# Will this change to a Trainium2 kernel pass its check?

The kernel runs 3 model parts in a row (fnetl, yuan, dsdec) on the 8 cores of one Trainium2 chip. It is written with Tile and Bass and kept as a source tree under src/, which a build step joins into one file. The check builds it, runs it in the instruction-level simulator with the race detector on, and compares the outputs with a reference. The source before the change passes.

## The change

~~~diff
--- a/src/common/plan.py
+++ b/src/common/plan.py
@@ -149,8 +149,8 @@
     "Y2T": ("W8", 0, (128, 8, 24, 2), bf),
     "SG3": ("W9", 0, (128, 6, 24), bf),
     "GT3": ("W2", 0, (128, 2, 6, 24), f32),
-    "FR0": ("B", 0, (128, 8, 192), bf),
-    "FR1": ("B", 3072, (128, 8, 192), bf),
+    "FR0": ("D", 0, (128, 8, 192), bf),
+    "FR1": ("D", 3072, (128, 8, 192), bf),
     "FS0": ("W9", 576, (128, 8, 24), bf),
     "FS1": ("W9", 960, (128, 8, 24), bf),
     "HID3": ("W9", 1344, (128, 6, 24), bf),
--- a/src/dsdec/loads.py
+++ b/src/dsdec/loads.py
@@ -26,6 +26,6 @@
     src = ins["dsdec_w_o"]
     out[4:4] = [Load("WO3", a["WO3"], a["WO3"][:, h, :], src[128 * h : 128 * h + 128, :]) for h in range(2)]
     wd, src = a["WDN"], ins["dsdec_w_down"]
-    out += [Load(f"WD3:{k // 3}", wd, wd[:, k, :], src[128 * k : 128 * k + 128, :]) for k in range(5)]
-    return out + [Load("WD3:1", wd, wd[: HID - 640, 5, :], src[640:HID, :])]
+    out += [Load("WD3", wd, wd[:, k, :], src[128 * k : 128 * k + 128, :]) for k in range(5)]
+    return out + [Load("WD3", wd, wd[: HID - 640, 5, :], src[640:HID, :])]
 
--- a/src/dsdec/stage_attend.py
+++ b/src/dsdec/stage_attend.py
@@ -91,10 +91,13 @@
                 p, lat = prt[:MINE, t, 32 * b : 32 * b + 32], a["LNB"][:MINE, :]
             ins = nc.tensor.matmul(out, p, lat, start=t == 0, stop=t == TILES)
     return pe.tick(ins)
-def run(kit):
+def run(kit, meanwhile):
     nc, a, pe, act, dve = kit.nc, kit.arena, kit.pe, kit.act, kit.dve
     with kit.section("dsdec_attend") as s:
         kit.stream.feed(until="WU3:3", after=(kit.pool, kit.pool.tick(nc.gpsimd.nop())))
+        for part in range(2):
+            kit.pool.tick(nc.gpsimd.memset(a[f"FR{part}"][:], 0.0))
+        s.ends(kit.pool, *a.get("FR0", "FR1"))
         placed = place_queries(kit, (0, 1))
         new_token.latent_row(kit, 5, 6)
         made = new_token.key_column(kit, 7)
@@ -103,16 +106,12 @@
         s.ends(pe, a["GQ"])
         counts = [scores(kit, half) for half in range(2)]
         s.ends(pe, *a.get(*(f"{name}{b}" for name in ("LATT", "ROTT") for b in range(MINE))))
-        pe.hold(nc.gpsimd, counts[1])
-        kit.pool.chain()
-        for part in range(2):
-            kit.pool.tick(nc.gpsimd.memset(a[f"FR{part}"][:], 0.0))
-        s.ends(kit.pool, *a.get("FR0", "FR1"))
         maximum(kit, 0, counts[0])
         turned = new_token.turned(kit, made, 7, 3)
         maximum(kit, 1, counts[1])
         dve.hold(nc.tensor, turned)
         maximum(kit, 2, new_score(kit))
+        meanwhile(s)
         done, fresh, rate = softmax(kit)
         pe.hold(nc.scalar, context(kit, done, fresh))
         dve.hold(nc.scalar)
--- a/src/dsdec/stage_out.py
+++ b/src/dsdec/stage_out.py
@@ -4,7 +4,6 @@
 def run(kit):
     nc, a, pe, act, dve = kit.nc, kit.arena, kit.pe, kit.act, kit.dve
     with kit.section("dsdec_out") as s:
-        kit.stream.feed(until="WD3:0", after=(kit.pool, kit.pool.tick(nc.gpsimd.nop())))
         turned = a.bank(2, 2 * KC * B, dtype=mybir.dt.bfloat16).rearrange("p (h k t) -> p h k t", h=2, k=KC)
         for head in range(2):
             for k in range(KC):
--- a/src/fnetl/stage_ffn.py
+++ b/src/fnetl/stage_ffn.py
@@ -88,7 +88,7 @@
     with kit.section("fnetl_even_up") as s:
         folds = FoldHalves(kit, ("WK", range(KD)))
         up(kit, EVEN, (4, 5, 6, 7), lambda m: folds.steps(2))
-        kit.stream.feed(until="WQ", after=(pe, 3))
+        kit.stream.feed(until="WV", after=(pe, 2))
         nc.scalar.preload_act_table_set(norm.TABLES)
         s.ends_all(pe, act)
         s.last()
--- a/src/schedule.py
+++ b/src/schedule.py
@@ -90,7 +90,7 @@
     stage_queries.run(kit)
     send(scatter_tokens(a["QS"][:], a["GQ"][:]))
     stage_cache.turn(kit, 1, (1, 2, 3, 6, 7))
-    stage_attend.run(kit)
+    stage_attend.run(kit, lambda s: stage_finish.summed(kit, s, 0))
     kit.tc.no_sync_barrier()
     contexts = [scatter_rows(a["CTX"][32 * b : 32 * b + 16, :], a["GC"][8 * b : 8 * b + 8]) for b in range(3)]
     rows = rows_to_root(kit, 1, a["Y1R"][:], lambda rows: rows.rearrange("t (h f) -> (t h) f", h=2))
@@ -98,6 +98,7 @@
     products = [gather(flat(a[f"OS{h}"]), a[f"GO{h}"][:]) for h in range(2)]
     with kit.exchange.over(*(part.dst for part in (*contexts, *products, rows, *sums))):
         send(*contexts)
+        stage_finish.second(kit)
         stage_out.run(kit)
         kit.exchange.start(*products)
         stage_finish.run(kit)
--- a/src/yuan/attend.py
+++ b/src/yuan/attend.py
@@ -83,25 +83,29 @@
         p.raw(j)
     s.ends(pe, *a.get("GZ", "WK", "WQ"))
     p.scale_tables()
-    for j in range(4):
-        p.product(j)
-    folds.steps(KZ)
+    p.product(0)
+    p.product(1)
+    folds.steps(2)
+    p.product(2)
+    folds.steps(2)
+    p.product(3)
     p.turn(0)
     p.turn(1)
     p.turn_leaves(0, act)
     p.turn_leaves(1, act)
     p.rates(4)
     p.turn(2)
+    folds.steps(2)
     p.turn_leaves(2, act)
-    dve.hold(nc.tensor, p.by_block)
-    act.hold(nc.tensor, p.rates_out)
-    dve.hold(nc.tensor, folds.added[-1])
-    p.values(0)
-    p.values_leave(0, act)
+    folds.steps(2)
     act.hold(nc.tensor, p.turned[1][1])
     dve.hold(nc.tensor, p.products[2])
     heads[0].score()
+    dve.hold(nc.tensor, folds.added[-1])
+    act.hold(nc.tensor, p.rates_out)
+    p.values(0)
     heads[0].maxima()
+    p.values_leave(0, act)
     p.turn(3)
     p.turn_leaves(3, dve)
     heads[0].exponentials()
--- a/src/yuan/stage_finish.py
+++ b/src/yuan/stage_finish.py
@@ -2,14 +2,21 @@
 from src.common import fold
 from src.yuan.config import KZ, ROWS
 ADD = mybir.AluOpType.add
+BANKS = (7, 0)
+def summed(kit, s, part):
+    fold.receive(kit, s, f"IN{part}", BANKS[part], first=True)
+def second(kit):
+    with kit.section("yuan_fold") as s:
+        summed(kit, s, 1)
+        s.last()
+        s.ends(kit.pe, kit.arena["CB"])
+        s.ends_all(kit.pe)
 def run(kit):
     nc, a, pe, act, dve = kit.nc, kit.arena, kit.pe, kit.act, kit.dve
     with kit.section("yuan_finish") as s:
-        y, full = a["Y1T"], [fold.receive(kit, s, f"IN{part}", part, first=True) for part in range(2)]
-        kit.stream.feed(until="WD3:1", after=(pe, 2))
+        y = a["Y1T"]
         for part in range(2):
-            bank = a.bank(part, 320).rearrange("p (m t) -> p m t", m=KZ)
-            pe.hold(nc.vector, full[part])
+            bank = a.bank(BANKS[part], 320).rearrange("p (m t) -> p m t", m=KZ)
             n = dve.tick(nc.vector.tensor_tensor(y[:, :, :, part], bank, a["X2"][:, KZ * part : KZ * part + KZ, :], ADD))
         dve.hold(nc.tensor, n)
         rows = a.bank(2, 1024, rows=2 * ROWS, dtype=mybir.dt.bfloat16)
@@ -17,6 +24,7 @@
             both = y[:, j].rearrange("p t h -> p (t h)")
             ins = nc.tensor.transpose(rows[:, 128 * j : 128 * j + 128], both, a["CB"][:, :128])
         pe.hold(nc.scalar, pe.tick(ins))
+        kit.stream.feed(until="WD3", after=(pe, pe.n))
         act.tick(nc.scalar.copy(a["Y1R"][:], rows))
         s.ends(act, a["Y1R"])
         s.last()
~~~

## Review

The diff moves FR0 and FR1 from region B to region D in src/common/plan.py near line 152. This look at that table asks which other tiles lie in region D at byte offsets 0 to 6143, and which regions the other tiles of the changed stages occupy.

~~~text
$ cat -n src/common/plan.py | sed -n '100,179p'
100	    "GT": ("W2", 0, (128, 2, 2, 320), bf),
101	    "RATE": ("W7", 0, (128, 8, 40), f32),
102	    "SQ2": ("W2", 2560, (128, 16, 40), bf),
103	    "H2T0": ("W2", 3840, (128, 8, 40), bf),
104	    "H2T1": ("W2", 4480, (128, 8, 40), bf),
105	    "HID": ("W6", 0, (128, 6, 320), bf),
106	    "SG": ("W9", 0, (128, 2, 320), bf),
107	    "Y1T": ("W8", 0, (128, 8, 40, 2), bf),
108	    "Y1R": ("W11", 0, (80, 1024), bf),
109	    "XM": ("W11", 0, (128, 16, 24), bf),
110	    "P240": ("W7", 0, (128, 8, 24), bf),
111	    "P241": ("W7", 384, (128, 8, 24), bf),
112	    "WG3": ("A", 0, (128, 16, 684), bf),
113	    "WU3": ("A", 21888, (128, 16, 684), bf),
114	    "LATT0": ("B", 0, (128, 4, 1024), bf),
115	    "LATT1": ("B", 8192, (128, 4, 1024), bf),
116	    "LATT2": ("B", 16384, (128, 4, 1024), bf),
117	    "ROTT0": ("B", 24576, (128, 1024), bf),
118	    "ROTT1": ("B", 26624, (128, 1024), bf),
119	    "ROTT2": ("B", 28672, (128, 1024), bf),
120	    "WQ3": ("D", 0, (128, 16, 384), bf),
121	    "WKV": ("W14", 0, (128, 16, 72), bf),
122	    "LAT0": ("F", 0, (128, 8, 512), bf),
123	    "LAT1": ("F", 8192, (128, 8, 512), bf),
124	    "LAT2": ("F", 16384, (128, 8, 512), bf),
125	    "ROT0": ("F", 24576, (128, 8, 64), bf),
126	    "ROT1": ("F", 25600, (128, 8, 64), bf),
127	    "ROT2": ("F", 26624, (128, 8, 64), bf),
128	    "WUK": ("H", 0, (128, 4, 256), bf),
129	    "WUV": ("H", 2048, (128, 4, 256), bf),
130	    "WUKT": ("B", 30720, (128, 2, 512), bf),
131	    "WO3": ("H", 4096, (128, 2, 2048), bf),
132	    "GX0": ("W2", 0, (128, 8, 192), bf),
133	    "GX1": ("W2", 3072, (128, 8, 192), bf),
134	    "X3T": ("W12", 0, (128, 16, 24), bf),
135	    "GO0": ("OUT", 0, (128, 8, 192), bf),
136	    "GO1": ("OUT", 3072, (128, 8, 192), bf),
137	    "SQQ": ("W9", 0, (128, 16, 24), bf),
138	    "HQ0": ("W9", 768, (128, 8, 24), bf),
139	    "HQ1": ("W9", 1152, (128, 8, 24), bf),
140	    "X4": ("W1", 0, (128, 16, 24), f32),
141	    "DR": ("W2", 0, (128, 576), f32),
142	    "SQ3": ("W2", 2560, (128, 16, 24), bf),
143	    "H3T": ("W2", 3840, (128, 16, 24), bf),
144	    "PR": ("W6", 0, (128, 1040), bf),
145	    "PRT": ("W6", 2080, (128, 9, 96), bf),
146	    "CTX": ("W6", 3808, (128, 512), bf),
147	    "OS0": ("W7", 0, (128, 8, 24), bf),
148	    "OS1": ("W7", 384, (128, 8, 24), bf),
149	    "Y2T": ("W8", 0, (128, 8, 24, 2), bf),
150	    "SG3": ("W9", 0, (128, 6, 24), bf),
151	    "GT3": ("W2", 0, (128, 2, 6, 24), f32),
152	    "FR0": ("B", 0, (128, 8, 192), bf),
153	    "FR1": ("B", 3072, (128, 8, 192), bf),
154	    "FS0": ("W9", 576, (128, 8, 24), bf),
155	    "FS1": ("W9", 960, (128, 8, 24), bf),
156	    "HID3": ("W9", 1344, (128, 6, 24), bf),
157	    "Y2R0": ("W11", 0, (48, 512), bf),
158	    "Y2R1": ("W11", 2048, (48, 512), bf),
159	    "QS": ("OUT", 0, (24, 1224), bf),
160	    "GQ": ("OUT", 2464, (24, 1224), bf),
161	    "KT": ("W13", 0, (128, 3), bf),
162	    "GC": ("OUT", 6144, (24, 2, 512), bf),
163	    "GCT": ("W13", 1152, (128, 2, 4, 24), bf),
164	    "QB": ("W13", 1536, (128, 4, 24), bf),
165	    "MX3": ("W13", 1728, (128, 2, 24), bf),
166	    "LNT": ("W13", 1824, (128, 5, 3), bf),
167	    "PD": ("W13", 1856, (128, 3), bf),
168	    "LNB": ("W13", 64, (3, 512), bf),
169	}
~~~

The last lines show WQ3 at region D offset 0, and FR0 at 0 with FR1 at 3072 in the changed plan, so FR0 and FR1 may meet WQ3. WDN was not among those lines. This read of the upper part asks for the other D tiles, and the places of WDN, IN0, IN1 and X2.

~~~text
$ cat -n src/common/plan.py | sed -n '21,99p'
21	    "W13": 1920,
22	    "W14": 2304,
23	}
24	PLACES = {
25	    "CB": ("K", 0, (128, 444), bf),
26	    "ONES_B": ("K", 1280, (128, 128), bf),
27	    "IDF": ("K", 1536, (128, 128), f32),
28	    "VECB": ("K", 2048, (128, 108), bf),
29	    "YGA": ("K", 2272, (128, 16), f32),
30	    "EPS": ("K", 2336, (128, 1), f32),
31	    "TURN3": ("K", 2368, (128, 2), bf),
32	    "COS2": ("K", 2400, (128, 320), bf),
33	    "SIN2": ("K", 3040, (128, 320), bf),
34	    "M3": ("K", 3680, (128, 128), bf),
35	    "STAT": ("K", 4064, (128, 64), f32),
36	    "LNR": ("K", 4320, (128, 160), f32),
37	    "GCR": ("K", 4960, (3, 512), bf),
38	    "QP": ("K", 5984, (128, 5, 3, 32), bf),
39	    "IMW": ("K", 6944, (128, 2, 128), bf),
40	    "MASKS": ("K", 7488, (128, 3), f32),
41	    "X": ("A", 0, (128, 5, 512), bf),
42	    "CD": ("A", 5120, (128, 4, 1024), bf),
43	    "SD": ("A", 13312, (128, 4, 1024), bf),
44	    "CT": ("A", 21504, (80, 2, 2, 640), bf),
45	    "X1R": ("C", 0, (128, 2, 8, 40), f32),
46	    "CTT": ("A", 26624, (128, 5, 320), bf),
47	    "PT": ("A", 29824, (128, 4, 2, 160), bf),
48	    "XH": ("A", 32384, (80, 2, 512), bf),
49	    "PS": ("A", 34432, (128, 2, 8, 80), bf),
50	    "PX": ("W8", 0, (128, 8, 80), bf),
51	    "TABF": ("C", 8768, (128, 316), f32),
52	    "VECR": ("C", 10816, (128, 128), bf),
53	    "CSN": ("C", 11584, (80, 2, 4, 64), bf),
54	    "Y0R": ("W11", 2048, (128, 1024), bf),
55	    "H1": ("C", 12800, (128, 4, 640), bf),
56	    "WU1": ("D", 0, (128, 8, 512), bf),
57	    "WD1": ("D", 8192, (128, 4, 1024), bf),
58	    "FOLD": ("H", 0, (128, 4, 256), bf),
59	    "VS": ("W1", 0, (128, 8, 80), f32),
60	    "CV": ("W2", 0, (128, 8, 80), f32),
61	    "SQ": ("W2", 2560, (128, 8, 80), bf),
62	    "X1B0": ("W2", 3840, (128, 8, 40), bf),
63	    "X1B1": ("W2", 4480, (128, 8, 40), bf),
64	    "VB": ("W7", 0, (128, 8, 80), bf),
65	    "Y0T": ("W8", 0, (128, 8, 80), bf),
66	    "SUME": ("C", 17920, (128, 8, 320), bf),
67	    "CVE": ("C", 7680, (128, 8, 40), f32),
68	    "SQE": ("C", 8960, (128, 8, 40), bf),
69	    "VBE": ("C", 9600, (128, 8, 40), bf),
70	    "VSE": ("C", 10240, (128, 8, 40), f32),
71	    "SUM0": ("H", 2048, (128, 8, 320), bf),
72	    "SUM1": ("H", 7168, (128, 8, 320), bf),
73	    "OUT0": ("OUT", 0, (128, 8, 320), bf),
74	    "OUT1": ("OUT", 5120, (128, 8, 320), bf),
75	    "IN0": ("IN", 0, (128, 8, 320), bf),
76	    "IN1": ("IN", 5120, (128, 8, 320), bf),
77	    "GATE0": ("A", 0, (128, 8, 688), bf),
78	    "UP0": ("A", 11008, (128, 8, 688), bf),
79	    "GATE1": ("A", 22016, (128, 8, 688), bf),
80	    "UP1": ("A", 33024, (128, 8, 688), bf),
81	    "WQ": ("B", 0, (128, 16, 256), bf),
82	    "WK": ("B", 8192, (128, 16, 256), bf),
83	    "WV": ("B", 16384, (128, 16, 256), bf),
84	    "WO": ("B", 24576, (128, 2, 2048), bf),
85	    "WDN": ("C", 0, (128, 6, 2048), bf),
86	    "ZR": ("W12", 0, (128, 8, 40), bf),
87	    "LNZ": ("K", 4960, (128, 80), f32),
88	    "RATEZ": ("W9", 0, (128, 8, 40), f32),
89	    "CRS": ("W1", 0, (128, 2, 320), f32),
90	    "GZ": ("C", 2560, (128, 8, 320), bf),
91	    "GZC": ("C", 7680, (128, 8, 320), bf),
92	    "PTT": ("D", 0, (128, 2, 3, 320), bf),
93	    "V": ("D", 3840, (128, 3, 256), bf),
94	    "P": ("D", 5376, (128, 2, 3, 320), bf),
95	    "QK": ("D", 9216, (128, 4, 320), bf),
96	    "AB0": ("D", 11776, (128, 2, 2, 320), bf),
97	    "AB1": ("W6", 0, (128, 2, 2, 320), bf),
98	    "MIX": ("D", 14336, (128, 2, 320), bf),
99	    "X2": ("W1", 0, (128, 16, 40), f32),
~~~

The last lines place WDN at C offset 0, WQ3, WU1, PTT, V and P are the D neighbours of FR0 and FR1, and IN0 and IN1 fill region IN; the region sizes above W13 were not shown. This read of the changed attend stage, named in the diff, asks which PSUM banks it uses after the new hook and what waits precede the moved memsets.

~~~text
$ cat -n src/dsdec/stage_attend.py | sed -n '46,123p'
46	    nc, a, pe, act, dve = kit.nc, kit.arena, kit.pe, kit.act, kit.dve
47	    stat = a["STAT"]
48	    top, total = stat[:ROWS, 16:19], stat[:ROWS, 24:27]
49	    low, whole, rate = (stat[:ROWS, 32 + j : 33 + j] for j in range(3))
50	    banks = [a.bank(0, 512, rows=ROWS), a.bank(1, 512, rows=ROWS), a.bank(2, 1, rows=ROWS)]
51	    dve.chain()
52	    dve.hold(nc.scalar, dve.tick(nc.vector.tensor_reduce(low, top, AX.X, ALU.max, negate=True)))
53	    done = []
54	    for i, bank in enumerate(banks):
55	        cols = slice(512 * i, 512 * i + 512) if i < 2 else slice(1024, 1025)
56	        ins = nc.scalar.activation(a["PR"][:ROWS, cols], bank, ACTF.Exp, bias=low, accum_out=total[:, i : i + 1])
57	        done.append(act.tick(ins))
58	    act.hold(nc.vector, done[2])
59	    dve.tick(nc.vector.tensor_reduce(whole, total, AX.X, ALU.add))
60	    dve.chain()
61	    dve.tick(nc.vector.reciprocal(rate, whole))
62	    fresh = dve.tick(nc.vector.tensor_scalar_mul(a["PD"][:ROWS, :], a["CB"][:ROWS, BLOCKS : BLOCKS + 3], a["PR"][:ROWS, 1024:1025]))
63	    return done, fresh, rate
64	def context(kit, done, fresh):
65	    nc, a, pe, act, dve = kit.nc, kit.arena, kit.pe, kit.act, kit.dve
66	    ident, prt = a["CB"], a["PRT"]
67	    moved = []
68	    for half in range(2):
69	        act.hold(nc.tensor, done[half])
70	        turned = a.bank(3 + half, 4 * ROWS, dtype=BF)
71	        for t in range(4):
72	            at = 128 * (4 * half + t)
73	            ins = nc.tensor.transpose(turned[:, ROWS * t : ROWS * t + ROWS], a["PR"][:ROWS, at : at + 128], ident[:ROWS, :ROWS])
74	        line, engine = (act, nc.scalar) if half else (dve, nc.vector)
75	        copy = nc.scalar.copy if half else nc.vector.tensor_copy
76	        pe.hold(engine, pe.tick(ins))
77	        moved.append((line, line.tick(copy(prt[:, 4 * half : 4 * half + 4, :].rearrange("p t r -> p (t r)"), turned))))
78	    dve.hold(nc.tensor, fresh)
79	    last = a.bank(5, ROWS, rows=MINE, dtype=BF)
80	    pe.hold(nc.vector, pe.tick(nc.tensor.transpose(last, a["PD"][:ROWS, :], ident[:ROWS, :ROWS])))
81	    moved.append((dve, dve.tick(nc.vector.tensor_copy(prt[:MINE, TILES, :], last))))
82	    for t in range(TILES + 1):
83	        if t % 4 == 0:
84	            line, count = moved[t // 4]
85	            line.hold(nc.tensor, count)
86	        for b in range(MINE):
87	            out = a.bank(6, 512)[32 * b : 32 * b + 32, :]
88	            if t < TILES:
89	                p, lat = prt[:, t, 32 * b : 32 * b + 32], a[f"LAT{b}"][:, t, :]
90	            else:
91	                p, lat = prt[:MINE, t, 32 * b : 32 * b + 32], a["LNB"][:MINE, :]
92	            ins = nc.tensor.matmul(out, p, lat, start=t == 0, stop=t == TILES)
93	    return pe.tick(ins)
94	def run(kit):
95	    nc, a, pe, act, dve = kit.nc, kit.arena, kit.pe, kit.act, kit.dve
96	    with kit.section("dsdec_attend") as s:
97	        kit.stream.feed(until="WU3:3", after=(kit.pool, kit.pool.tick(nc.gpsimd.nop())))
98	        placed = place_queries(kit, (0, 1))
99	        new_token.latent_row(kit, 5, 6)
100	        made = new_token.key_column(kit, 7)
101	        for line, count in placed:
102	            line.hold(nc.tensor, count)
103	        s.ends(pe, a["GQ"])
104	        counts = [scores(kit, half) for half in range(2)]
105	        s.ends(pe, *a.get(*(f"{name}{b}" for name in ("LATT", "ROTT") for b in range(MINE))))
106	        pe.hold(nc.gpsimd, counts[1])
107	        kit.pool.chain()
108	        for part in range(2):
109	            kit.pool.tick(nc.gpsimd.memset(a[f"FR{part}"][:], 0.0))
110	        s.ends(kit.pool, *a.get("FR0", "FR1"))
111	        maximum(kit, 0, counts[0])
112	        turned = new_token.turned(kit, made, 7, 3)
113	        maximum(kit, 1, counts[1])
114	        dve.hold(nc.tensor, turned)
115	        maximum(kit, 2, new_score(kit))
116	        done, fresh, rate = softmax(kit)
117	        pe.hold(nc.scalar, context(kit, done, fresh))
118	        dve.hold(nc.scalar)
119	        act.tick(nc.scalar.mul(a["CTX"][:ROWS, :], a.bank(6, 512, rows=ROWS), rate))
120	        s.ends(act, a["CTX"])
121	        s.last()
122	        s.ends(pe, *a.get("QP", "CB", "LNB", "M3", "KT", "LNT", "PR", "PD", "PRT", "LAT0", "LAT1", "LAT2"))
123	        s.ends(act, *a.get("QP", "DR", "STAT", "EPS", "PR", "PRT"))
~~~

The diff makes stage_out follow the new second fold and drops its stream feed. This read of src/dsdec/stage_out.py, a file of the diff, asks which PSUM banks it writes while the folded sums must survive in banks 7 and 0, and how it uses FR0, FR1 or region D.

~~~text
$ cat -n src/dsdec/stage_out.py | sed -n '1,50p'
1	from concourse import mybir
2	from src.common.layout import cols
3	from src.dsdec.config import B, KC, KD
4	def run(kit):
5	    nc, a, pe, act, dve = kit.nc, kit.arena, kit.pe, kit.act, kit.dve
6	    with kit.section("dsdec_out") as s:
7	        kit.stream.feed(until="WD3:0", after=(kit.pool, kit.pool.tick(nc.gpsimd.nop())))
8	        turned = a.bank(2, 2 * KC * B, dtype=mybir.dt.bfloat16).rearrange("p (h k t) -> p h k t", h=2, k=KC)
9	        for head in range(2):
10	            for k in range(KC):
11	                ins = nc.tensor.transpose(turned[:, head, k, :], a["GC"][:, head, cols(k)], a["CB"][:B, :B])
12	        pe.hold(nc.vector, pe.tick(ins))
13	        dve.hold(nc.tensor, dve.tick(nc.vector.tensor_copy(a["GCT"][:], turned)))
14	        mixed = a.bank(0, 2 * B).rearrange("p (h t) -> p h t", h=2)
15	        for head in range(2):
16	            for k in range(KC):
17	                latents = a["GCT"][:, head, k, :].rearrange("p (b r) -> p r b", b=3)
18	                w = a["WUV"][:, k, 128 * head : 128 * head + 128]
19	                ins = nc.tensor.matmul(mixed[:, head, :], w, latents, start=k == 0, stop=k == KC - 1)
20	        pe.hold(nc.vector, pe.tick(ins))
21	        dve.hold(nc.tensor, dve.tick(nc.vector.tensor_copy(a["MX3"][:], mixed)))
22	        for half in range(2):
23	            out = a.bank((1, 3)[half], KD // 2 * B).rearrange("p (m t) -> p m t", m=KD // 2)
24	            for m in range(KD // 2):
25	                for head in range(2):
26	                    w = a["WO3"][:, head, cols(KD // 2 * half + m)]
27	                    ins = nc.tensor.matmul(out[:, m, :], w, a["MX3"][:, head, :], start=head == 0, stop=head == 1)
28	            line, copy = (dve, nc.vector.tensor_copy) if half else (act, nc.scalar.copy)
29	            pe.hold(line.engine, pe.tick(ins))
30	            line.tick(copy(a[f"OS{half}"][:], out))
31	            s.ends(line, a[f"OS{half}"])
32	        s.last()
33	        s.ends(pe, *a.get("CB", "GC", "GCT", "WUV", "WO3", "MX3"))
34	        s.ends(dve, *a.get("GCT", "MX3"))
35	        s.ends_all(pe, act, dve)
~~~

stage_out line 14 takes bank 0 for mixed between the new second fold into bank 0 and the read in yuan_finish, and lines 51 to 87 of stage_attend use banks 0 to 6. FR0 and FR1 do not occur in stage_out. This grep from those names asks where bank, hold, feed, receive, ends, and the FR and WQ3 uses are defined.

~~~text
$ grep -rnE 'def (bank|hold|feed|receive|ends|ends_all|section|chain|tick|get|last|turned|maximum|key_column|latent_row)\b|WQ3|FR\{|"FR|WD3|WDN|"IN\{?|f"IN|\.second|Y1R|GX' src
src/schedule.py:31:    return (gather(flat(kit.arena[f"{name}{part}"]), kit.arena[f"IN{part}"][:]) for part in range(2))
src/schedule.py:45:    with exchange.over(*a.get("IN0", "IN1")):
src/schedule.py:60:    with exchange.over(*a.get("SUM0", "SUM1", "IN0", "IN1", "RATE")):
src/schedule.py:83:    last_rows = [gather(flat(a[f"P24{part}"]), a[f"GX{part}"][:]) for part in range(2)]
src/schedule.py:84:    rows = [scatter(a[f"OUT{part}"][:], a[f"IN{part}"][:]) for part in range(2)]
src/schedule.py:96:    rows = rows_to_root(kit, 1, a["Y1R"][:], lambda rows: rows.rearrange("t (h f) -> (t h) f", h=2))
src/schedule.py:97:    sums = [to_root(flat(a[f"FS{h}"]), a[f"FR{h}"][:], lambda r, h=h: a[f"FR{h}"][:, r, :], own=False) for h in range(2)]
src/common/section.py:13:    def ends(self, line, *tensors):
src/common/section.py:15:    def ends_all(self, *lines):
src/common/section.py:20:    def last(self):
src/common/kit.py:19:    def section(self, name):
src/common/arena.py:28:    def get(self, *names):
src/common/arena.py:30:    def bank(self, i, cols, *, rows=128, at=0, dtype=mybir.dt.float32):
src/common/lines.py:6:    def tick(self, instruction):
src/common/lines.py:10:    def hold(self, engine, count=None):
src/common/lines.py:12:    def chain(self):
src/common/stream.py:22:    def feed(self, size=None, *, until=None, after=None):
src/common/stream.py:54:    def hold(self, engine, *keys):
src/common/plan.py:12:    "IN": 10240,
src/common/plan.py:75:    "IN0": ("IN", 0, (128, 8, 320), bf),
src/common/plan.py:76:    "IN1": ("IN", 5120, (128, 8, 320), bf),
src/common/plan.py:85:    "WDN": ("C", 0, (128, 6, 2048), bf),
src/common/plan.py:108:    "Y1R": ("W11", 0, (80, 1024), bf),
src/common/plan.py:120:    "WQ3": ("D", 0, (128, 16, 384), bf),
src/common/plan.py:132:    "GX0": ("W2", 0, (128, 8, 192), bf),
src/common/plan.py:133:    "GX1": ("W2", 3072, (128, 8, 192), bf),
src/common/plan.py:152:    "FR0": ("B", 0, (128, 8, 192), bf),
src/common/plan.py:153:    "FR1": ("B", 3072, (128, 8, 192), bf),
src/common/fold.py:7:def receive(kit, s, place, bank, *, first=False, cols=slice(0, 320), last=True):
src/fnetl/stage_ffn.py:33:    got, out = a[f"IN{part}"][:].rearrange("p r (k t) -> p r k t", k=KD), a["H1"][:, :, ALL * part : ALL * part + ALL]
src/fnetl/stage_ffn.py:83:        s.ends(pe, *a.get("IN0", "H1", "WU1", "WD1", "VECB"))
src/fnetl/stage_ffn.py:95:        s.ends(pe, *a.get("IN1", "WU1"))
src/dsdec/stage_out.py:7:        kit.stream.feed(until="WD3:0", after=(kit.pool, kit.pool.tick(nc.gpsimd.nop())))
src/dsdec/stage_ffn.py:60:                    w = a["WDN"][: FT[k][1], k, cols(KD // 2 * part + m)]
src/dsdec/stage_ffn.py:79:        s.ends(pe, *a.get("X3T", "GO0", "GO1", "CB", "SQ3", "ONES_B", "WG3", "WU3", "HID3", "WDN"))
src/dsdec/stage_finish.py:12:                got = a[f"FR{part}"][:, r, :] if r else own
src/dsdec/stage_finish.py:29:        s.ends(pe, *a.get("FR0", "FR1", "FS0", "FS1", "CB", "Y2T"))
src/dsdec/stage_attend.py:41:def maximum(kit, i, count):
src/dsdec/stage_attend.py:109:            kit.pool.tick(nc.gpsimd.memset(a[f"FR{part}"][:], 0.0))
src/dsdec/stage_attend.py:110:        s.ends(kit.pool, *a.get("FR0", "FR1"))
(66 lines in all)
~~~

The grep placed hold in src/common/lines.py line 10, feed in src/common/stream.py line 22, receive in src/common/fold.py line 7 and bank in src/common/arena.py line 30, and its printed lines, 40 of the 66, gave no WQ3 reader by name. Hazards named: mixed over the bank 0 sum, WQ3 under FR0, the fold in bank 7 against new_token, feed order, and the IN arrival. This read asks whether bank 0 is fixed memory.

~~~text
$ cat -n src/common/arena.py | sed -n '1,45p'
1	from concourse import mybir
2	from src.common.plan import PLACES, REGIONS
3	BANK = 512
4	SIZE = {mybir.dt.bfloat16: 2, mybir.dt.float32: 4}
5	class Arena:
6	    def __init__(self, nc):
7	        self.nc, self.placed = nc, {}
8	        total = sum(REGIONS.values())
9	        nc.alloc_sbuf_tensor("arena", [128, total], mybir.dt.uint8, align_bytes=64)
10	        base = nc.sbuf_base - total
11	        self.start = {}
12	        for name, size in REGIONS.items():
13	            self.start[name] = base
14	            base += size
15	        self.touched = set()
16	        self.used = set()
17	        self.banks = [nc.alloc_psum_tensor(f"bank{i}", [128, BANK], mybir.dt.float32) for i in range(8)]
18	    def __getitem__(self, name):
19	        self.used.add(name)
20	        if name not in self.placed:
21	            region, offset, shape, dtype = PLACES[name]
22	            size = SIZE[dtype]
23	            for n in shape[1:]:
24	                size *= n
25	            assert offset + size <= REGIONS[region], (name, offset + size, REGIONS[region])
26	            self.placed[name] = self.nc.alloc_sbuf_tensor_at(name, list(shape), dtype, offset=self.start[region] + offset)
27	        return self.placed[name]
28	    def get(self, *names):
29	        return [self[name] for name in names]
30	    def bank(self, i, cols, *, rows=128, at=0, dtype=mybir.dt.float32):
31	        self.touched.add(i)
32	        whole = self.banks[i][:]
33	        return (whole if dtype == mybir.dt.float32 else whole.bitcast(dtype))[:rows, at : at + cols]
~~~

This read of src/common/fold.py, from the grep at its line 7, asks what receive writes into the bank passed to it, with which start flag, and which waits it takes on IN0, IN1 and the bank.

~~~text
$ cat -n src/common/fold.py | sed -n '1,60p'
1	from concourse import mybir
2	def part_view(kit, part, blocks):
3	    return kit.arena[f"OUT{part}"][:].rearrange("p s (m t) -> p s m t", m=blocks)
4	def start(kit, bank, residual):
5	    identity = kit.arena["CB"][:, :128] if residual.dtype == mybir.dt.bfloat16 else kit.arena["IDF"][:]
6	    return kit.nc.tensor.matmul(kit.arena.bank(bank, residual.free_size()), identity, residual, start=True, stop=False)
7	def receive(kit, s, place, bank, *, first=False, cols=slice(0, 320), last=True):
8	    nc, a, got = kit.nc, kit.arena, kit.arena[place]
9	    for r in range(8):
10	        out = a.bank(bank, cols.stop - cols.start)
11	        ins = nc.tensor.matmul(out, a["CB"][:, :128], got[:, r, cols], start=first and r == 0, stop=r == 7)
12	    count = kit.pe.tick(ins)
13	    if last:
14	        s.ends(kit.pe, got)
15	    return count
~~~

The diff puts the second fold before stage_out.run in src/schedule.py, and summed inside stage_attend. This read of lines 58 to 115 asks in what order the sends, folds and stages are emitted.

~~~text
$ cat -n src/schedule.py | sed -n '58,115p'
58	def yuan(kit):
59	    a, exchange, send = kit.arena, kit.exchange, kit.exchange.send
60	    with exchange.over(*a.get("SUM0", "SUM1", "IN0", "IN1", "RATE")):
61	        sums, inputs = [list(parts) for parts in (scatter_parts(kit), halves(kit, "H2T"))]
62	        stage_attention.run(kit)
63	        exchange.start(sums[0])
64	        exchange.arrive(block=True)
65	        exchange.start(sums[1])
66	        exchange.arrive()
67	        stage_norm.even(kit)
68	        yuan_norm.run(kit, 0)
69	        exchange.start(inputs[0])
70	        stage_norm.even_scaled(kit)
71	        stage_cache.turn(kit, 2, (4, 7, 5, 6))
72	        stage_norm.rows(kit, 0)
73	        yuan_norm.run(kit, 1)
74	        exchange.start(inputs[1])
75	        yuan_norm.rates(kit)
76	        exchange.start(gather(a["LNR"][:, 80:120], a["RATE"][:]))
77	        exchange.arrive(1)
78	        yuan_ffn.first(kit)
79	        exchange.arrive()
80	    send(rows_to_root(kit, 0, a["Y0R"][:80, :], lambda rows: rows))
81	    store(kit, kit.nc.gpsimd, 0)
82	    yuan_ffn.run(kit, dsdec_loads.keys(kit))
83	    last_rows = [gather(flat(a[f"P24{part}"]), a[f"GX{part}"][:]) for part in range(2)]
84	    rows = [scatter(a[f"OUT{part}"][:], a[f"IN{part}"][:]) for part in range(2)]
85	    send(*(x for pair in zip(last_rows, rows) for x in pair))
86	def dsdec(kit):
87	    nc, a, send = kit.nc, kit.arena, kit.exchange.send
88	    stage_cache.run(kit, 0)
89	    stage_queries.first(kit)
90	    stage_queries.run(kit)
91	    send(scatter_tokens(a["QS"][:], a["GQ"][:]))
92	    stage_cache.turn(kit, 1, (1, 2, 3, 6, 7))
93	    stage_attend.run(kit)
94	    kit.tc.no_sync_barrier()
95	    contexts = [scatter_rows(a["CTX"][32 * b : 32 * b + 16, :], a["GC"][8 * b : 8 * b + 8]) for b in range(3)]
96	    rows = rows_to_root(kit, 1, a["Y1R"][:], lambda rows: rows.rearrange("t (h f) -> (t h) f", h=2))
97	    sums = [to_root(flat(a[f"FS{h}"]), a[f"FR{h}"][:], lambda r, h=h: a[f"FR{h}"][:, r, :], own=False) for h in range(2)]
98	    products = [gather(flat(a[f"OS{h}"]), a[f"GO{h}"][:]) for h in range(2)]
99	    with kit.exchange.over(*(part.dst for part in (*contexts, *products, rows, *sums))):
100	        send(*contexts)
101	        stage_out.run(kit)
102	        kit.exchange.start(*products)
103	        stage_finish.run(kit)
104	        send(rows)
105	        store(kit, nc.sync, 1)
106	        dsdec_ffn.run(kit)
107	        send(*sums)
108	    dsdec_finish.run(kit)
109	    out = kit.outs[2][:, :].rearrange("t (h j) -> (t h) j", h=2)
110	    for half, engine in enumerate((nc.scalar, nc.sync)):
111	        engine.dma_start(out[:, 512 * half : 512 * half + 512], a[f"Y2R{half}"][:])
~~~

The diff renames the WD3 feed keys, removes one feed, moves another and changes the until and after of a third. This read of src/common/stream.py, from the grep at its lines 22 and 54, asks how until picks the loads and how after gates them.

~~~text
$ cat -n src/common/stream.py | sed -n '1,75p'
1	from collections import namedtuple
2	RING = 7
3	Load = namedtuple("Load", "key target dst src")
4	Ticket = namedtuple("Ticket", "section sem value")
5	def kilobytes(load):
6	    return load.dst.free_nbytes() / 1024
7	class Stream:
8	    def __init__(self, tc):
9	        self.nc = tc.nc
10	        self.sems = [tc.alloc_semaphore(f"stream_{i}") for i in range(RING)]
11	        self.counts = [0] * RING
12	        self.turn = 0
13	        self.section = None
14	        self.group = []
15	        self.pending, self.tickets = [], {}
16	        self.sides = [tc.alloc_semaphore(f"stream_side{i}") for i in range(2)]
17	    def enter(self, section):
18	        self.section, self.counts = section, [0] * RING
19	    def plan(self, *lists):
20	        for loads in lists:
21	            self.pending += loads
22	    def feed(self, size=None, *, until=None, after=None):
23	        if after:
24	            after[0].hold(self.nc.sync, after[1])
25	        if until:
26	            size = sum(map(kilobytes, self.pending[: 1 + max(i for i, x in enumerate(self.pending) if x.key == until)]))
27	        while self.pending and size >= kilobytes(self.pending[0]) - 0.01:
28	            load = self.pending.pop(0)
29	            size -= kilobytes(load)
30	            self.start(load)
31	    def aside(self, engine, loads, lane):
32	        for load in loads:
33	            engine.dma_start(load.dst, load.src).then_inc(self.sides[lane], 16)
34	        for load in loads:
35	            self.section.at(self.sides[lane], 16 * len(loads), (load.target,))
36	            self.tickets[load.key] = [Ticket(self.section, self.sides[lane], 16 * len(loads))]
37	    def start(self, load):
38	        engine = self.nc.sync
39	        if self.group and self.group[-1].key != load.key:
40	            self.close()
41	        i = self.turn % RING
42	        if not self.group and self.counts[i]:
43	            engine.wait_ge(self.sems[i], self.counts[i])
44	        engine.dma_start(load.dst, load.src).then_inc(self.sems[i], 16)
45	        self.counts[i] += 16
46	        self.group.append(load)
47	    def close(self):
48	        if self.group:
49	            i = self.turn % RING
50	            self.section.at(self.sems[i], self.counts[i], {id(load.target): load.target for load in self.group}.values())
51	            self.tickets.setdefault(self.group[0].key, []).append(Ticket(self.section, self.sems[i], self.counts[i]))
52	            self.group = []
53	            self.turn += 1
54	    def hold(self, engine, *keys):
55	        self.close()
56	        for ticket in (t for key in keys for t in self.tickets[key]):
57	            if ticket.section is self.section:
58	                engine.wait_ge(ticket.sem, ticket.value)
~~~

Banks are fixed PSUM tensors, receive accumulates eight matmuls into columns 0 to 319, and start=True at stage_out line 19 meets them. until takes the last entry with the key; open are the loads of WV, WQ3 against the memsets, bank 7 and yuan attention. This read of src/common/section.py, from the grep, asks how ends orders sections on shared bytes.

~~~text
$ cat -n src/common/section.py | sed -n '1,60p'
1	class Section:
2	    def __init__(self, kit, name):
3	        self.kit, self.done = kit, {}
4	        self.guard = kit.tc.tile_critical(name=name, done=self.done)
5	    def __enter__(self):
6	        for line in self.kit.lines:
7	            line.n = 0
8	        self.kit.arena.touched.clear()
9	        self.kit.arena.used.clear()
10	        self.kit.stream.enter(self)
11	        self.guard.__enter__()
12	        return self
13	    def ends(self, line, *tensors):
14	        self.at(line.sem, line.n, tensors)
15	    def ends_all(self, *lines):
16	        for line in lines:
17	            self.ends(line, *(self.kit.arena.banks[i] for i in sorted(self.kit.arena.touched)))
18	    def at(self, sem, value, tensors):
19	        self.done.setdefault((sem, value), []).extend(t[:] for t in tensors)
20	    def last(self):
21	        for line in self.kit.lines:
22	            if line.n:
23	                line.chain()
24	                line.tick(line.engine.nop())
25	                self.at(line.sem, line.n, ())
26	    def __exit__(self, *exc):
27	        self.kit.stream.close()
28	        listed = {t.name for tensors in self.done.values() for t in tensors}
29	        missing = {name for name in self.kit.arena.used if self.kit.arena.placed[name].name not in listed}
30	        assert exc[0] or not missing, f"done= leaves out {sorted(missing)}: the section would drain"
31	        for line in self.kit.lines:
32	            assert exc[0] or not line.n or (line.sem, line.n) in self.done, "last() is missing"
33	        return self.guard.__exit__(*exc)
~~~

This read of src/yuan/attend.py around the attend hunk asks which waits score, values, turn, product and the folds take, now that values(0) follows score() and the folds interleave with the products.

~~~text
$ cat -n src/yuan/attend.py | sed -n '66,140p'
66	        copy = kit.nc.scalar.copy if line is kit.act else kit.nc.vector.tensor_copy
67	        flat = a.bank(TURNED[self.head], 600, dtype=mybir.dt.bfloat16)
68	        kit.pe.hold(engine, full)
69	        for j, (first, rows) in enumerate(TT):
70	            ins = copy(a["PTT"][:rows, self.head, j, : T - first], flat[:rows, STARTS[j] : STARTS[j] + T - first])
71	        return line.tick(ins)
72	    def mix(self):
73	        a, out = self.kit.arena, self.kit.arena.bank(MIXED[self.head], T)
74	        for j, (first, rows) in enumerate(TT):
75	            v = a["V"][:rows, j, 128 * self.head : 128 * self.head + 128]
76	            ins = self.kit.nc.tensor.matmul(out[:, first:], v, a["PTT"][:rows, self.head, j, : T - first], start=j == 0, stop=j == 2)
77	        return self.kit.pe.tick(ins)
78	def run(kit, s, output):
79	    nc, a, pe, act, dve = kit.nc, kit.arena, kit.pe, kit.act, kit.dve
80	    p, heads = Projection(kit, s), [Head(kit, 0), Head(kit, 1)]
81	    folds = FoldHalves(kit, ("WV", range(KZ)))
82	    for j in range(4):
83	        p.raw(j)
84	    s.ends(pe, *a.get("GZ", "WK", "WQ"))
85	    p.scale_tables()
86	    for j in range(4):
87	        p.product(j)
88	    folds.steps(KZ)
89	    p.turn(0)
90	    p.turn(1)
91	    p.turn_leaves(0, act)
92	    p.turn_leaves(1, act)
93	    p.rates(4)
94	    p.turn(2)
95	    p.turn_leaves(2, act)
96	    dve.hold(nc.tensor, p.by_block)
97	    act.hold(nc.tensor, p.rates_out)
98	    dve.hold(nc.tensor, folds.added[-1])
99	    p.values(0)
100	    p.values_leave(0, act)
101	    act.hold(nc.tensor, p.turned[1][1])
102	    dve.hold(nc.tensor, p.products[2])
103	    heads[0].score()
104	    heads[0].maxima()
105	    p.turn(3)
106	    p.turn_leaves(3, dve)
107	    heads[0].exponentials()
108	    act.hold(nc.tensor, p.values_out[0][1])
109	    p.values(1)
110	    p.values_leave(1, act)
111	    act.hold(nc.tensor, p.turned[2][1])
112	    dve.hold(nc.tensor, p.turned[3][1])
113	    heads[1].score()
114	    heads[1].maxima()
115	    heads[1].exponentials()
116	    p.values(2)
117	    s.ends(pe, *a.get("GZC", "WV"))
118	    heads[0].normalise()
119	    p.values_leave(2, dve)
120	    act.hold(nc.tensor, heads[0].raised[0])
121	    full = heads[0].turn()
122	    turned = heads[0].turned_leave(full, act, nc.scalar)
123	    heads[1].normalise()
124	    for line, count in p.values_out:
125	        line.hold(nc.tensor, count)
126	    act.hold(nc.tensor, turned)
127	    mixed = heads[0].mix()
128	    full = heads[1].turn()
129	    turned = heads[1].turned_leave(full, dve, nc.vector)
130	    pe.hold(nc.scalar, mixed)
131	    act.hold(nc.tensor, act.tick(nc.scalar.copy(a["MIX"][:, 0, :], a.bank(MIXED[0], T))))
132	    for m in range(AHEAD // 2):
133	        output(0, m)
134	    dve.hold(nc.tensor, turned)
135	    pe.hold(nc.scalar, heads[1].mix())
136	    for m in range(AHEAD // 2, AHEAD):
137	        output(0, m)
138	    return act.tick(nc.scalar.copy(a["MIX"][:, 1, :], a.bank(MIXED[1], T)))
~~~

This grep over src, from WQ3's missing reader, asks which lines name WQ3's reads.

~~~text
$ grep -rnE '"W[QV]3?"|def (score|maxima|values|values_leave|product|turn|steps|turned)\(|(self|kit|a|arena)\.bank\((0|7|[a-z(])' src
src/common/evacuate.py:11:            outs.append(a.bank(banks[m % len(banks)], 8 * tokens))
src/common/constants.py:61:    turned = a.bank(bank, ROWS, dtype=mybir.dt.bfloat16)
src/common/plan.py:81:    "WQ": ("B", 0, (128, 16, 256), bf),
src/common/plan.py:83:    "WV": ("B", 16384, (128, 16, 256), bf),
src/common/plan.py:120:    "WQ3": ("D", 0, (128, 16, 384), bf),
src/common/fold.py:6:    return kit.nc.tensor.matmul(kit.arena.bank(bank, residual.free_size()), identity, residual, start=True, stop=False)
src/common/fold.py:10:        out = a.bank(bank, cols.stop - cols.start)
src/fnetl/stage_rows.py:29:        count, rate = norm.centered(kit, full, banks, [a.bank(4, 80), a.bank(7, 80)], vec(kit, "fnetl_g_a0"), tokens=ROWS)
src/fnetl/stage_ffn.py:37:            ins = nc.tensor.matmul(a.bank(banks[m], ALL), a["WU1"][:, k, cols(m)], got[:, :, k, :], start=k == 0, stop=k == KD - 1)
src/fnetl/stage_ffn.py:44:        filled.append(act.tick(nc.scalar.activation(out[:, m, :], a.bank(banks[m], ALL), GELU, bias=bias_of(kit)[:, m : m + 1])))
src/fnetl/stage_ffn.py:61:    def product(blocks, outs):
src/fnetl/stage_ffn.py:91:        kit.stream.feed(until="WQ", after=(pe, 3))
src/fnetl/stage_ffn.py:108:        FoldHalves(kit, ("WQ", range(FIRST_FOLDS, KD))).steps(KD)
src/fnetl/stage_ffn.py:111:        s.ends(act, *a.get("WQ", "FOLD", "YGA"))
src/fnetl/stage_ffn.py:112:        s.ends(dve, *a.get("YGA", "WQ", "FOLD"))
src/fnetl/dft.py:14:        turned, at = a.bank(bank, 2 * PAIR * len(blocks), dtype=mybir.dt.bfloat16), 0
src/fnetl/dft.py:25:    return kit.arena.bank(bank, 2 * PAIR).rearrange("p (w m t) -> p w m t", w=2, m=2)
src/fnetl/dft.py:76:    banks = [a.bank(bank, 4 * ROWS) for bank in W_BANKS]
src/fnetl/stage_norm.py:17:        banks, sums = [[a.bank(bank, 4 * HALF)] for bank in (0, 1)], [a.bank(bank, HALF) for bank in (2, 3)]
src/fnetl/stage_norm.py:21:        folds = FoldHalves(kit, ("WQ", range(stage_ffn.FIRST_FOLDS)))
src/fnetl/stage_norm.py:28:        s.ends(act, *a.get("VB", "VS", "CV", "SQ", "LNR", "Y0T", "EPS", "SQ2", "WQ", "FOLD", "YGA"))
src/fnetl/stage_norm.py:29:        s.ends(dve, *a.get("VB", "VS", "CV", "LNR", "Y0T", "VECB", "WQ", "FOLD", "YGA"))
src/fnetl/stage_norm.py:35:        banks, sums = [[a.bank(bank, 4 * HALF)] for bank in (4, 5)], [a.bank(bank, HALF) for bank in (6, 7)]
src/fnetl/stage_norm.py:51:        turned = a.bank(bank, 1024, rows=ROWS, dtype=mybir.dt.bfloat16)
src/dsdec/stage_out.py:14:        mixed = a.bank(0, 2 * B).rearrange("p (h t) -> p h t", h=2)
src/dsdec/stage_out.py:23:            out = a.bank((1, 3)[half], KD // 2 * B).rearrange("p (m t) -> p m t", m=KD // 2)
src/dsdec/stage_cache.py:15:        out = a.bank(banks[n % len(banks)], width, rows=rows, dtype=BF)
src/dsdec/stage_cache.py:24:def turn(kit, b, banks):
src/dsdec/stage_ffn.py:22:        gates, ups = ([a.bank(bank, 3 * B).rearrange("p (m t) -> p m t", m=3) for bank in banks] for banks in ((1, 6), (2, 7)))
src/dsdec/stage_finish.py:13:                ins = nc.tensor.matmul(a.bank(part, HALF * B), a["CB"][:, :128], got, start=r == 0, stop=r == 7)
src/dsdec/stage_finish.py:16:            total = a.bank(part, HALF * B).rearrange("p (m t) -> p m t", m=HALF)
src/dsdec/stage_attend.py:11:        turned = a.bank(banks[head], (KC + 1) * B, dtype=BF).rearrange("p (k t) -> p k t", t=B)
src/dsdec/stage_attend.py:30:            out = a.bank(half, 512)[32 * b : 32 * b + 32, :]
src/dsdec/stage_attend.py:43:    bank = kit.arena.bank(i, 512 if i < 2 else 1, rows=ROWS)
src/dsdec/stage_attend.py:50:    banks = [a.bank(0, 512, rows=ROWS), a.bank(1, 512, rows=ROWS), a.bank(2, 1, rows=ROWS)]
src/dsdec/loads.py:21:    out += layout.load(kit, "WQ3", "dsdec_w_q")
src/dsdec/stage_queries.py:12:        self.down, self.total, self.rows = a.bank(3, DOWN, rows=B), a.bank(7, B), a.bank(6, 1, rows=B)
src/dsdec/stage_queries.py:15:        m, total = slice(HALF * part, HALF * part + HALF), a.bank(part, HALF * B)
src/dsdec/stage_queries.py:30:                w = a["WQ3"][:, HALF * part + k, first : first + count]
src/dsdec/stage_queries.py:61:        s.ends(pe, *a.get("CB", "WQ3", "WKV", "HQ0", "SQQ", "ONES_B"))
(75 lines in all)
~~~

src/common/section.py shows that ends registers tensors against a semaphore and a count in the done that is passed to tile_critical, and the grep put WQ3's read at stage_queries line 30 and its ends on pe at line 61. The yuan lines show values(0) with its fold and rate waits, but its bank was not shown. The open question for the check is whether mixed in bank 0 destroys the second folded sum.

## Verdict

1. The change folds IN0 into bank 7 inside stage_attend and IN1 into bank 0 before stage_out; yuan_finish then reads both. Before, fold.receive ran inside yuan_finish after stage_out, into banks 0 and 1.
2. arena.py lines 17 and 30 to 33 make each bank one fixed PSUM tensor. fold.py lines 9 to 11 put the sum in columns 0 to 319 of bank 0.
3. stage_out.py lines 14 to 19 then write mixed, 2*B columns of bank 0, with start=True at k == 0. These matmuls follow second on the tensor engine, so nothing races there, but the first columns of the IN1 sum are replaced. stage_finish adds bank 0 to X2 and writes the result into Y1T. Its lost vector hold is covered by the holds at stage_out lines 12 and 20, which wait for later tensor work.
4. Bank 0's earlier exponentials are awaited by the tensor engine at stage_attend line 69. Bank 7 is taken after the hold on turned at stage_attend's old line 114, but the new_token readers were not read: likely safe.
5. FR0 and FR1 overlap WQ3 in D. stage_queries lines 61 and 106 register WQ3's ends on pe for later sections, so the memsets likely wait; Tile's rule was not read.
6. Open: the banks of yuan's values and score, the load order behind WV, and Tile's release of WDN's region. All weigh less than step 3, which corrupts Y1 deterministically.

Forecast: wrong values.

## The check

~~~text
tile_stack_fnetl_yuan_dsdec.py: 39 modules, 2106 lines
Relative error of output 0 in the simulator: 3.311e-03
Relative error of output 1 in the simulator: 1.173e-01
Relative error of output 2 in the simulator: 7.509e-03
E   AssertionError: relative error 1.172670e-01 > 2e-2 in output 1
E   assert 0.11726704428100833 < 0.02
1 failed
~~~

## Finding the cause

Only output 1 failed, at 1.173e-01, which matches the forecast that mixed overwrites the IN1 sum in bank 0. This read of src/yuan/stage_finish.py, now changed, asks which banks its reads take, which engines close them with ends_all, and whether a bank beside 0 and 7 for mixed would stay clear of it.

~~~text
$ cat -n src/yuan/stage_finish.py | sed -n '1,40p'
1	from concourse import mybir
2	from src.common import fold
3	from src.yuan.config import KZ, ROWS
4	ADD = mybir.AluOpType.add
5	BANKS = (7, 0)
6	def summed(kit, s, part):
7	    fold.receive(kit, s, f"IN{part}", BANKS[part], first=True)
8	def second(kit):
9	    with kit.section("yuan_fold") as s:
10	        summed(kit, s, 1)
11	        s.last()
12	        s.ends(kit.pe, kit.arena["CB"])
13	        s.ends_all(kit.pe)
14	def run(kit):
15	    nc, a, pe, act, dve = kit.nc, kit.arena, kit.pe, kit.act, kit.dve
16	    with kit.section("yuan_finish") as s:
17	        y = a["Y1T"]
18	        for part in range(2):
19	            bank = a.bank(BANKS[part], 320).rearrange("p (m t) -> p m t", m=KZ)
20	            n = dve.tick(nc.vector.tensor_tensor(y[:, :, :, part], bank, a["X2"][:, KZ * part : KZ * part + KZ, :], ADD))
21	        dve.hold(nc.tensor, n)
22	        rows = a.bank(2, 1024, rows=2 * ROWS, dtype=mybir.dt.bfloat16)
23	        for j in range(KZ):
24	            both = y[:, j].rearrange("p t h -> p (t h)")
25	            ins = nc.tensor.transpose(rows[:, 128 * j : 128 * j + 128], both, a["CB"][:, :128])
26	        pe.hold(nc.scalar, pe.tick(ins))
27	        kit.stream.feed(until="WD3", after=(pe, pe.n))
28	        act.tick(nc.scalar.copy(a["Y1R"][:], rows))
29	        s.ends(act, a["Y1R"])
30	        s.last()
31	        s.ends(pe, *a.get("Y1T", "CB"))
32	        s.ends(dve, *a.get("Y1T", "X2"))
33	        s.ends_all(pe, act, dve)
~~~

This read of the changed src/dsdec/stage_attend.py asks which lines last touch bank 4, the candidate for mixed, and whether the tensor engine waits for the reader of that bank before the end of the stage.

~~~text
$ cat -n src/dsdec/stage_attend.py | sed -n '64,130p'
64	def context(kit, done, fresh):
65	    nc, a, pe, act, dve = kit.nc, kit.arena, kit.pe, kit.act, kit.dve
66	    ident, prt = a["CB"], a["PRT"]
67	    moved = []
68	    for half in range(2):
69	        act.hold(nc.tensor, done[half])
70	        turned = a.bank(3 + half, 4 * ROWS, dtype=BF)
71	        for t in range(4):
72	            at = 128 * (4 * half + t)
73	            ins = nc.tensor.transpose(turned[:, ROWS * t : ROWS * t + ROWS], a["PR"][:ROWS, at : at + 128], ident[:ROWS, :ROWS])
74	        line, engine = (act, nc.scalar) if half else (dve, nc.vector)
75	        copy = nc.scalar.copy if half else nc.vector.tensor_copy
76	        pe.hold(engine, pe.tick(ins))
77	        moved.append((line, line.tick(copy(prt[:, 4 * half : 4 * half + 4, :].rearrange("p t r -> p (t r)"), turned))))
78	    dve.hold(nc.tensor, fresh)
79	    last = a.bank(5, ROWS, rows=MINE, dtype=BF)
80	    pe.hold(nc.vector, pe.tick(nc.tensor.transpose(last, a["PD"][:ROWS, :], ident[:ROWS, :ROWS])))
81	    moved.append((dve, dve.tick(nc.vector.tensor_copy(prt[:MINE, TILES, :], last))))
82	    for t in range(TILES + 1):
83	        if t % 4 == 0:
84	            line, count = moved[t // 4]
85	            line.hold(nc.tensor, count)
86	        for b in range(MINE):
87	            out = a.bank(6, 512)[32 * b : 32 * b + 32, :]
88	            if t < TILES:
89	                p, lat = prt[:, t, 32 * b : 32 * b + 32], a[f"LAT{b}"][:, t, :]
90	            else:
91	                p, lat = prt[:MINE, t, 32 * b : 32 * b + 32], a["LNB"][:MINE, :]
92	            ins = nc.tensor.matmul(out, p, lat, start=t == 0, stop=t == TILES)
93	    return pe.tick(ins)
94	def run(kit, meanwhile):
95	    nc, a, pe, act, dve = kit.nc, kit.arena, kit.pe, kit.act, kit.dve
96	    with kit.section("dsdec_attend") as s:
97	        kit.stream.feed(until="WU3:3", after=(kit.pool, kit.pool.tick(nc.gpsimd.nop())))
98	        for part in range(2):
99	            kit.pool.tick(nc.gpsimd.memset(a[f"FR{part}"][:], 0.0))
100	        s.ends(kit.pool, *a.get("FR0", "FR1"))
101	        placed = place_queries(kit, (0, 1))
102	        new_token.latent_row(kit, 5, 6)
103	        made = new_token.key_column(kit, 7)
104	        for line, count in placed:
105	            line.hold(nc.tensor, count)
106	        s.ends(pe, a["GQ"])
107	        counts = [scores(kit, half) for half in range(2)]
108	        s.ends(pe, *a.get(*(f"{name}{b}" for name in ("LATT", "ROTT") for b in range(MINE))))
109	        maximum(kit, 0, counts[0])
110	        turned = new_token.turned(kit, made, 7, 3)
111	        maximum(kit, 1, counts[1])
112	        dve.hold(nc.tensor, turned)
113	        maximum(kit, 2, new_score(kit))
114	        meanwhile(s)
115	        done, fresh, rate = softmax(kit)
116	        pe.hold(nc.scalar, context(kit, done, fresh))
117	        dve.hold(nc.scalar)
118	        act.tick(nc.scalar.mul(a["CTX"][:ROWS, :], a.bank(6, 512, rows=ROWS), rate))
119	        s.ends(act, a["CTX"])
120	        s.last()
121	        s.ends(pe, *a.get("QP", "CB", "LNB", "M3", "KT", "LNT", "PR", "PD", "PRT", "LAT0", "LAT1", "LAT2"))
122	        s.ends(act, *a.get("QP", "DR", "STAT", "EPS", "PR", "PRT"))
123	        s.ends(dve, *a.get("QP", "KT", "LNB", "GCR", "LNT", "STAT", "PR", "PD", "PRT", "CB"))
124	        s.ends_all(pe, act, dve)
~~~

This read of the changed src/schedule.py asks whether only the contexts' send stands between stage_attend, the second fold, stage_out and stage_finish, or whether another stage writes a bank while banks 7 and 0 hold the sums.

~~~text
$ cat -n src/schedule.py | sed -n '86,113p'
86	def dsdec(kit):
87	    nc, a, send = kit.nc, kit.arena, kit.exchange.send
88	    stage_cache.run(kit, 0)
89	    stage_queries.first(kit)
90	    stage_queries.run(kit)
91	    send(scatter_tokens(a["QS"][:], a["GQ"][:]))
92	    stage_cache.turn(kit, 1, (1, 2, 3, 6, 7))
93	    stage_attend.run(kit, lambda s: stage_finish.summed(kit, s, 0))
94	    kit.tc.no_sync_barrier()
95	    contexts = [scatter_rows(a["CTX"][32 * b : 32 * b + 16, :], a["GC"][8 * b : 8 * b + 8]) for b in range(3)]
96	    rows = rows_to_root(kit, 1, a["Y1R"][:], lambda rows: rows.rearrange("t (h f) -> (t h) f", h=2))
97	    sums = [to_root(flat(a[f"FS{h}"]), a[f"FR{h}"][:], lambda r, h=h: a[f"FR{h}"][:, r, :], own=False) for h in range(2)]
98	    products = [gather(flat(a[f"OS{h}"]), a[f"GO{h}"][:]) for h in range(2)]
99	    with kit.exchange.over(*(part.dst for part in (*contexts, *products, rows, *sums))):
100	        send(*contexts)
101	        stage_finish.second(kit)
102	        stage_out.run(kit)
103	        kit.exchange.start(*products)
104	        stage_finish.run(kit)
105	        send(rows)
106	        store(kit, nc.sync, 1)
107	        dsdec_ffn.run(kit)
108	        send(*sums)
109	    dsdec_finish.run(kit)
110	    out = kit.outs[2][:, :].rearrange("t (h j) -> (t h) j", h=2)
111	    for half, engine in enumerate((nc.scalar, nc.sync)):
112	        engine.dma_start(out[:, 512 * half : 512 * half + 512], a[f"Y2R{half}"][:])
~~~

The last lines show stage_attend closing all its banks at line 124, no other stage between it and the second fold, and yuan_finish reading banks 7, 0 and then writing bank 2. Bank 4's copy is awaited at lines 83 to 85. The question is whether mixed in bank 4 brings output 1 within 2e-2.

The check names output 1, at 1.173e-01, and outputs 0 and 2 pass. src/schedule.py lines 101 to 104 run stage_finish.second, then stage_out.run, then stage_finish.run. BANKS in src/yuan/stage_finish.py line 5 places the IN1 sum in columns 0 to 319 of bank 0. stage_out's mixed is a view of bank 0 from column 0, 2*B columns wide, and its first matmul of each head has start=True, so those columns of the sum are replaced by the mixed values before stage_finish line 20 adds the bank to X2 and writes Y1T. The change set this off by moving the fold ahead of stage_out while mixed kept bank 0. Banks 2, 1 and 3 are stage_out's other banks; bank 4 is used by neither stage_out nor stage_finish.

~~~diff
--- a/src/dsdec/stage_out.py
+++ b/src/dsdec/stage_out.py
@@ -10,7 +10,7 @@
                 ins = nc.tensor.transpose(turned[:, head, k, :], a["GC"][:, head, cols(k)], a["CB"][:B, :B])
         pe.hold(nc.vector, pe.tick(ins))
         dve.hold(nc.tensor, dve.tick(nc.vector.tensor_copy(a["GCT"][:], turned)))
-        mixed = a.bank(0, 2 * B).rearrange("p (h t) -> p h t", h=2)
+        mixed = a.bank(4, 2 * B).rearrange("p (h t) -> p h t", h=2)
         for head in range(2):
             for k in range(KC):
                 latents = a["GCT"][:, head, k, :].rearrange("p (b r) -> p r b", b=3)
~~~

The kernel likely builds and passes. Output 1 should fall from 1.173e-01 to a few thousandths, since the IN1 sum in bank 0 then survives until stage_finish reads it. Outputs 0 and 2 should stay near 3.311e-03 and 7.509e-03, as bank 4 is ordered behind the attend stage's copy.

~~~text
tile_stack_fnetl_yuan_dsdec.py: 39 modules, 2106 lines
Relative error of output 0 in the simulator: 3.311e-03
Relative error of output 1 in the simulator: 6.543e-03
Relative error of output 2 in the simulator: 7.509e-03
1 passed
~~~

## Why

The change folds IN1 into bank 0 in stage_finish.second, which src/schedule.py line 101 runs before stage_out.run. stage_out's mixed was also a view of bank 0, and the first matmul of each head has start=True, so the leading 2*B columns of the IN1 sum were replaced before src/yuan/stage_finish.py line 20 added bank 0 to X2 for Y1T. Output 1 failed at 1.173e-01, while outputs 0 and 2 stayed below 2e-2. Moving only mixed to bank 4 brought output 1 to 6.543e-03 and left the other two errors unchanged, so the shared bank accounts for the failure. In these runs, the IN1 sum held where no other result was written into its bank between the fold and the addition to X2, and failed where mixed was written there in between.

Read before the verdict: src/common/plan.py:100-179, src/common/plan.py:21-99, src/dsdec/stage_attend.py:46-123, src/dsdec/stage_out.py:1-50, src/common/arena.py:1-45, src/common/fold.py:1-60, src/schedule.py:58-115, src/common/stream.py:1-75, src/common/section.py:1-60, src/yuan/attend.py:66-140.
